# Will this change to a Trainium2 kernel pass its check?

The kernel runs 3 model parts in a row (swinl, vae, smol135) on the 8 cores of one Trainium2 chip. It is written with Tile and Bass and kept as a source tree under src/, which a build step joins into one file. The check builds it, runs it in the instruction-level simulator with the race detector on, and compares the outputs with a reference. The source before the change passes.

## The change

~~~diff
--- a/src/swinl/back.py
+++ b/src/swinl/back.py
@@ -3,22 +3,22 @@
 from src.swinl import ln2, mlp, oproj, out, plan
 from src.vae import plan as vae_plan
 def run(m, sent):
-    st, s, V = m.st, m.s, m.nc.vector
+    st, s = m.st, m.s
     st.wait("sp", sent)
     plan.chunks(m, ("down", 1), ("up", 2), ("down", 2), ("up", 3), ("down", 3))
     m.loads["c1"] = m.stream.send(vae_plan.conv(m, m.v.wc1, "c1"))
-    for g, batch in ((0, 0), (1, 0), (0, 1), (1, 1)):
-        oproj.heads(m, g, batch)
-    pipes.warm(m, 4, 4)
+    for g in range(2):
+        oproj.heads(m, g, 0)
+    pipes.warm(m, 4, 12)
     there = oproj.heads(m, 2, 0)
     st.wait("pe", m.late)
     late, i = consts.columns(m, 1, 5)
     i = st.pe(i)
-    later = oproj.heads(m, 2, 1)
+    for g in range(3):
+        later = oproj.heads(m, g, 1)
     m.projected = later[1]
-    st.wait("dve", there[1], i)
-    V.tensor_copy(m.c.vec1[:], late)
-    h2t, high = ln2.first(m, there)
+    h2t, high = ln2.first(m, there, late, i)
+    pipes.warm(m, 7, 5)
     low, tiles, gelus = mlp.run(m, h2t, high, later)
     m.nc.scalar.preload_act_table_set("sqrt_and_others")
     m.stat, read = out.stats(m, low)
@@ -33,6 +33,5 @@
     m.sent1 = exchange.over(m)
     plan.landed(m, "dve", plan.SEL)
     consts.rope(m)
-    st.wait("pe", gelus)
-    m.x2r = out.save_rest(m, mlp.rest(m, tiles))
+    m.rest = tiles
 
--- a/src/swinl/ln2.py
+++ b/src/swinl/ln2.py
@@ -2,13 +2,15 @@
 from src.common.api import ALU, BF16, IDENT
 from src.common.consts import column
 from src.swinl import oproj
-def first(m, there):
+def first(m, there, late, turned):
     s, st, V, S, P, n = m.s, m.st, m.nc.vector, m.nc.scalar, m.nc.tensor, 100
     (a, _), (b, _) = oproj.spots(m, 0)
     e = norms.token_stats(m, ((a, there[0]), (b, there[1])), s.st2[:n], s.mv2[:n])
     mean, rs = s.mv2[:n, 0:1], s.rs2[:n, 1:2]
     st.wait("act", e)
     e = st.act(norms.deviation(S, s.rs2[:n, 0:1], s.mv2[:n, 1:2], m.c.eps[:n, 0:1]))
+    st.wait("dve", turned)
+    V.tensor_copy(m.c.vec1[:], late)
     st.wait("dve", e)
     e = st.dve(m.nc.vector.reciprocal(rs, s.rs2[:n, 0:1]))
     st.wait("dve", e)
@@ -16,7 +18,6 @@
     low = st.dve(V.tensor_scalar(out=s.h2[:n, 0:384], in0=a, scalar1=mean, scalar2=rs, op0=ALU.subtract, op1=ALU.mult))
     st.wait("act", shift)
     high = st.act(S.activation(out=s.h2[:n, 384:768], in_=b, func=IDENT, scale=rs, bias=s.nb2[:n, :]))
-    S.preload_act_table_set("gelu_apprx_tanh_and_others")
     out = []
     for half, there in enumerate((low, high)):
         st.wait("pe", there)
@@ -31,6 +32,7 @@
             else:
                 i = S.activation(out=s.h2t[:, 3 + f, :], in_=spot(f), func=IDENT, scale=g, bias=b)
         out.append((st.dve, st.act)[half](i))
+    S.preload_act_table_set("gelu_apprx_tanh_and_others")
     return out, high
 def later(m, there):
     s, st, V, n = m.s, m.st, m.nc.vector, 64
--- a/src/swinl/mlp.py
+++ b/src/swinl/mlp.py
@@ -57,6 +57,7 @@
     return st.pe(i), tiles, done[-1]
 def rest(m, tiles):
     s = m.s
+    m.st.wait("pe", *m.loads["rest"])
     for u in range(HIDDEN):
         i = down(m, u, tiles[4:], s.hid, 4)
         if u == 1:
@@ -64,7 +65,7 @@
     return m.st.pe(i)
 def later_up(m, a, b, *there):
     s, st = m.s, m.st
-    st.wait("pe", m.h2tb, m.x2, m.x2r, *there)
+    st.wait("pe", m.h2tb, m.x2, *there)
     for u in range(a, b):
         i = up(m, u, m.bank[LATER[u // 8]][:, 64 * (u % 8) : 64 * (u % 8) + 64], s.h2tb, start=u % 8 == 0)
     return st.pe(i)
--- a/src/swinl/plan.py
+++ b/src/swinl/plan.py
@@ -23,7 +23,9 @@
 def up(m, c):
     return cut(m.s.wup[c][:], rows(m.ins["swinl_w_up"][:, 768 * c : 768 * c + 768]), 3)
 def down(m, c):
-    return cut(m.s.wdn[c][:], rows(m.ins["swinl_w_down"][768 * c : 768 * c + 768, :]), 3)
+    return cut(m.s.wdn[c][:, :, 0:512], rows(m.ins["swinl_w_down"][768 * c : 768 * c + 768, 0:512]), 2)
+def down_rest(m):
+    return [(m.s.wdn[c][:, :, 512:768], rows(m.ins["swinl_w_down"][768 * c : 768 * c + 768, 512:768])) for c in range(4)]
 def chunks(m, *names):
     for name, n in names:
         m.loads[name, n] = m.stream.send((up if name == "up" else down)(m, n))
--- a/src/vae/first.py
+++ b/src/vae/first.py
@@ -1,14 +1,15 @@
 from src.common import exchange, norms, pipes
-from src.swinl import mlp, out
-from src.vae import fold, gn, plan
+from src.swinl import mlp
+from src.swinl import plan as layer1
+from src.vae import gn, plan
 from src.vae.config import FIRST, N, NORM, TILES, WIDE, XS
 def run(m):
     v, st, V, S, P = m.v, m.st, m.nc.vector, m.nc.scalar, m.nc.tensor
     st.wait("sp", m.projected)
     m.biases = m.stream.send(plan.biases(m))
     st.wait("sp", m.sent1)
-    m.loads["k"] = m.stream.send(plan.attention(m, "k"), depth=4)
     m.loads["c2"] = m.stream.send(plan.conv(m, v.wc2, "c2"), depth=4)
+    m.loads["rest"] = m.stream.send(layer1.down_rest(m), depth=4)
     V.memset(v.s1[:, :, XS : XS + 1], 0.0)
     V.memset(v.s2[:, :, XS - 1 : XS], 0.0)
     spots = pipes.pairs(m, FIRST, XS - 1)
@@ -17,7 +18,7 @@
         P.matmul(spots[o], lhsT=v.ct[0:2, 128 * o : 128 * o + 128], rhs=m.c.ones[0:2, 0 : XS - 1], start=o % 2 == 0, stop=False, skip_group_check=True)
     scale = norms.group_scale(m, NORM, v.st1, (m.got["st1"], 16), "vae_g_r1", "vae_b_r1")
     S.preload_act_table_set("silu_and_others")
-    pipes.warm(m, 5, 12)
+    m.up1 = mlp.later_up(m, 0, 8)
     there = gn.activate(m, v.s1, lambda k: v.xs[:, :, k], WIDE, 2, scale, (m.got["tail"], 2), m.x2)
     done = pipes.conv(m, spots, v.wc1, v.s1, [(e, w) for e, w in zip(there, m.loads["c1"])])
     S.preload_act_table_set("sqrt_and_others")
@@ -30,8 +31,6 @@
         send.to_all(v.st2[:, send.r, :], v.sum2[:], m.got["st2"])
         send.finish()
     m.sent2 = exchange.over(m)
-    m.folded = fold.run(m, (2, 3))
-    m.yo = out.rows(m, 6, m.s.yo, out.tiles(m), m.x2, m.x2r)
-    m.up1 = mlp.later_up(m, 0, 8)
+    m.up2 = mlp.later_up(m, 8, 16)
     return spots
 
--- a/src/vae/fold.py
+++ b/src/vae/fold.py
@@ -1,7 +1,7 @@
 from src.common import pipes
 def run(m, banks):
     v, st = m.v, m.st
-    st.wait("pe", m.h2tb, *m.loads["k"])
+    st.wait("pe", *m.loads["k"])
     for n, bank in enumerate(banks):
         ps, e = pipes.flips(m, bank, [v.wk[:, c, 128 * e : 128 * e + 128] for e in (2 * n, 2 * n + 1) for c in range(4)])
         st.wait("dve", e)
--- a/src/vae/queries.py
+++ b/src/vae/queries.py
@@ -6,7 +6,7 @@
 from src.vae.config import ALL, NORM, SCALE, TILES
 def run(m, h):
     v, st, V, P = m.v, m.st, m.nc.vector, m.nc.tensor
-    st.wait("sp", m.sent4, m.conv2)
+    st.wait("sp", m.conv2, *((m.got[f"h{r}"], 2) for r in range(8)))
     m.stream.send(decode_plan.projections(m) + decode_plan.cache(m, "k", range(1, 6)) + decode_plan.cache(m, "v", range(6)) + decode_plan.out(m) + decode_plan.mlp(m))
     V.memset(v.one[0:1, :], 1.0)
     bias = st.dve(V.tensor_copy(v.bk[:], column(m, "vae_b_k", n=4)))
--- a/src/vae/second.py
+++ b/src/vae/second.py
@@ -1,23 +1,21 @@
 from src.common import exchange, norms, pipes
 from src.common.api import IDENT
-from src.smol135 import keys
 from src.smol135 import plan as decode_plan
-from src.swinl import mlp
-from src.vae import gn, plan
+from src.swinl import mlp, out
+from src.vae import fold, gn, plan
 from src.vae.config import ALL, HALO, N, NORM, SECOND, TAIL, TILES, WIDE, XS
 def run(m, first):
     v, st, V, S, P = m.v, m.st, m.nc.vector, m.nc.scalar, m.nc.tensor
     st.wait("sp", m.sent2)
-    m.loads["q"], m.loads["v"], m.loads["o"] = ([e] for e in m.stream.send(plan.attention(m, "q", "v", "o"), depth=4))
+    m.loads["k"], m.loads["q"], m.loads["v"], m.loads["o"] = ([e] for e in m.stream.send(plan.attention(m, "k", "q", "v", "o"), depth=4))
     m.loads["kn"] = m.stream.send(decode_plan.cache(m, "k", range(1)), depth=4)
     scale = norms.group_scale(m, NORM, v.st2, (m.got["st2"], 16), "vae_g_r2", "vae_b_r2")
     spots = pipes.pairs(m, SECOND, XS - 2)
-    st.wait("pe", *m.biases[2:], m.folded)
+    st.wait("pe", *m.biases[2:], m.h2tb)
     for o in range(TILES):
         P.matmul(spots[o], lhsT=v.b2[0:1, 128 * o : 128 * o + 128], rhs=m.c.ones[0:1, 0 : XS - 2], start=o % 2 == 0, stop=False, skip_group_check=True)
         P.matmul(spots[o], lhsT=m.c.eye, rhs=v.xs[:, HALO:XS, o], start=False, stop=False, skip_group_check=True)
     S.preload_act_table_set("silu_and_others")
-    m.up2 = mlp.later_up(m, 8, 16, m.yo)
     there = gn.activate(m, v.s2, lambda k: first[k], WIDE - 2, 1, scale)
     done = pipes.conv(m, spots, v.wc2, v.s2, [(e, w) for e, w in zip(there, m.loads["c2"])])
     S.preload_act_table_set("sqrt_and_others")
@@ -37,6 +35,9 @@
         send.finish()
     m.sent3 = exchange.over(m)
     m.conv2 = done[-1]
-    m.up3 = mlp.later_up(m, 16, 24)
-    keys.save(m, keys.turn(m, 0, (0, 1), m.loads["kn"][0]))
+    rest = mlp.rest(m, m.rest)
+    m.x2r = out.save_rest(m, rest)
+    fold.run(m, (0, 1))
+    m.yo = out.rows(m, 0, m.s.yo, out.tiles(m), m.x2, m.x2r)
+    m.up3 = mlp.later_up(m, 16, 24, m.x2r)
 
~~~

## Review

The warm matmuls in back.py now name banks 4 and 7, and fold imports pipes. Which bank columns do warm and flips in src/common/pipes.py write, and do they wait for earlier readers?

~~~text
$ cat -n src/common/pipes.py | sed -n '1,32p'
1	from src.common.api import BF16
2	def dense(m, spots, w, *sources):
3	    st, out = m.st, []
4	    for o in range(4):
5	        at = 0
6	        for src in sources:
7	            n = src.shape[2]
8	            for k in range(4):
9	                i = m.nc.tensor.matmul(spots[o][:, at : at + n], lhsT=w[:, k, 128 * o : 128 * o + 128], rhs=src[:, k, :], start=k == 0, stop=k == 3)
10	            at += n
11	        out.append(st.pe(i))
12	    return out
13	def pairs(m, banks, n):
14	    return [m.bank[banks[o // 2]][:, 256 * (o % 2) : 256 * (o % 2) + n] for o in range(4)]
15	def conv(m, spots, w, src, there):
16	    st, P, n, out = m.st, m.nc.tensor, spots[0].shape[1], []
17	    for k in range(4):
18	        st.wait("pe", *there[k])
19	        for o in range(4):
20	            for j in range(3):
21	                i = P.matmul(spots[o], lhsT=w[:, k, j, 128 * o : 128 * o + 128], rhs=src[:, k, j : j + n], start=False, stop=k == 3 and j == 2, skip_group_check=True)
22	            if k == 3 and o % 2:
23	                out.append(st.pe(i))
24	    return out
25	def flips(m, bank, blocks):
26	    ps = m.bank[bank][: blocks[0].shape[1]].bitcast(BF16)
27	    for n, block in enumerate(blocks):
28	        i = m.nc.tensor.transpose(out=ps[:, 128 * n : 128 * n + 128], in_=block, identity=m.c.eye)
29	    return ps[:, 0 : 128 * len(blocks)], m.st.pe(i)
30	def warm(m, bank, n, start=True):
31	    for _ in range(n):
32	        m.nc.tensor.matmul(m.bank[bank][:, 256:512], lhsT=m.c.eye, rhs=m.c.tab16[:], start=start, stop=True, skip_group_check=True)
~~~

The rest save and the output rows move to the end of second.run. Which tiles and banks do save_rest, rows and stats in src/swinl/out.py read and write, and on which engines?

~~~text
$ cat -n src/swinl/out.py | sed -n '1,29p'
1	from src.common.api import BF16, COPY
2	from src.common.cores import BLOCK, HALO
3	from src.vae import gn
4	def stats(m, there):
5	    s, st, V = m.s, m.st, m.nc.vector
6	    st.wait("dve", there)
7	    for k in range(4):
8	        i = V.bn_stats(out=s.st1[:, 6 * k : 6 * k + 6], in_=m.bank[6][:, 100 * k + HALO : 100 * k + HALO + BLOCK])
9	    read = st.dve(i)
10	    return gn.moments(m, s.st1[:], BLOCK, s.m2[:], s.sum[:], read), read
11	def save(m, there):
12	    m.st.wait("act", there)
13	    return m.st.act(m.nc.scalar.activation(out=m.v.xs[:, 0:100, :].rearrange("p t k -> p k t"), in_=m.bank[6][:, 0:400].rearrange("p (k t) -> p k t", k=4), func=COPY))
14	def save_rest(m, there):
15	    m.st.wait("act", there)
16	    return m.st.act(m.nc.scalar.activation(out=m.s.xr[:].rearrange("p k t -> p (k t)"), in_=m.bank[7][:, 0:200], func=COPY))
17	def rows(m, bank, out, tiles, *there, on="dve"):
18	    st, n = m.st, tiles[0].shape[1]
19	    ps = m.bank[bank][:n, 0:384].bitcast(BF16)
20	    st.wait("pe", *there)
21	    for f, tile in enumerate(tiles):
22	        i = m.nc.tensor.transpose(out=ps[:, 128 * f : 128 * f + 128], in_=tile, identity=m.c.eye)
23	    st.wait(on, st.pe(i))
24	    if on == "act":
25	        return st.act(m.nc.scalar.activation(out=out[:n, :], in_=ps, func=COPY))
26	    return st.dve(m.nc.vector.tensor_copy(out[:n, :], ps))
27	def tiles(m):
28	    own = slice(HALO, HALO + BLOCK)
29	    return [m.v.xs[:, own, f] for f in range(4)] + [m.s.xr[:, f, own] for f in range(2)]
~~~

The change removes keys.turn and keys.save from second.py. Which lines of src/ call keys?

~~~text
$ grep -rnE 'keys\.|"kn"|\bkn\b|later_up|m\.up[123]|m\.yo\b|m\.folded|m\.x2r|m\.sent4|m\.conv2|m\.h2tb' src
src/swinl/mlp.py:47:            m.h2tb = ln2.turn(m, h2b, x1b[1])
src/swinl/mlp.py:65:def later_up(m, a, b, *there):
src/swinl/mlp.py:67:    st.wait("pe", m.h2tb, m.x2, m.x2r, *there)
src/swinl/back.py:37:    m.x2r = out.save_rest(m, mlp.rest(m, tiles))
src/vae/first.py:33:    m.folded = fold.run(m, (2, 3))
src/vae/first.py:34:    m.yo = out.rows(m, 6, m.s.yo, out.tiles(m), m.x2, m.x2r)
src/vae/first.py:35:    m.up1 = mlp.later_up(m, 0, 8)
src/vae/queries.py:9:    st.wait("sp", m.sent4, m.conv2)
src/vae/queries.py:13:    hidden = mlp.later_gelu(m, (m.up1, m.up2, m.up3))
src/vae/fold.py:4:    st.wait("pe", m.h2tb, *m.loads["k"])
src/vae/normed.py:22:    m.sent4 = exchange.over(m)
src/vae/second.py:12:    m.loads["kn"] = m.stream.send(decode_plan.cache(m, "k", range(1)), depth=4)
src/vae/second.py:15:    st.wait("pe", *m.biases[2:], m.folded)
src/vae/second.py:20:    m.up2 = mlp.later_up(m, 8, 16, m.yo)
src/vae/second.py:39:    m.conv2 = done[-1]
src/vae/second.py:40:    m.up3 = mlp.later_up(m, 16, 24)
src/vae/second.py:41:    keys.save(m, keys.turn(m, 0, (0, 1), m.loads["kn"][0]))
src/common/arena.py:93:    m.d.name("kt", m.d.kn, m.d.kn)
src/smol135/attn.py:5:        turned[j] = keys.turn(m, j, banks, *there)
src/smol135/attn.py:7:        saved.append((j, keys.save(m, turned[j], on)))
src/smol135/plan.py:2:    t, src = (m.d.kn if n == "k" else m.d.vn), m.ins[f"smol135_{n}_past"]
src/smol135/prep.py:3:    st.wait("pool", m.up3, m.conv2)
src/smol135/keys.py:5:    return [(m.d.kt[:, j, a:b, :].rearrange("p t k -> p (t k)"), *pipes.flips(m, bank, [m.d.kn[:, j, t, :] for t in range(a, b)])) for a, b, bank in ((0, 8, banks[0]), (8, 11, banks[1]))]
~~~

The tail of second.run is where rest, save_rest, fold, rows and up3 now stand. Which lines of src/vae/second.py use banks 0 to 7 before that?

~~~text
$ cat -n src/vae/second.py | sed -n '1,41p'
1	from src.common import exchange, norms, pipes
2	from src.common.api import IDENT
3	from src.smol135 import keys
4	from src.smol135 import plan as decode_plan
5	from src.swinl import mlp
6	from src.vae import gn, plan
7	from src.vae.config import ALL, HALO, N, NORM, SECOND, TAIL, TILES, WIDE, XS
8	def run(m, first):
9	    v, st, V, S, P = m.v, m.st, m.nc.vector, m.nc.scalar, m.nc.tensor
10	    st.wait("sp", m.sent2)
11	    m.loads["q"], m.loads["v"], m.loads["o"] = ([e] for e in m.stream.send(plan.attention(m, "q", "v", "o"), depth=4))
12	    m.loads["kn"] = m.stream.send(decode_plan.cache(m, "k", range(1)), depth=4)
13	    scale = norms.group_scale(m, NORM, v.st2, (m.got["st2"], 16), "vae_g_r2", "vae_b_r2")
14	    spots = pipes.pairs(m, SECOND, XS - 2)
15	    st.wait("pe", *m.biases[2:], m.folded)
16	    for o in range(TILES):
17	        P.matmul(spots[o], lhsT=v.b2[0:1, 128 * o : 128 * o + 128], rhs=m.c.ones[0:1, 0 : XS - 2], start=o % 2 == 0, stop=False, skip_group_check=True)
18	        P.matmul(spots[o], lhsT=m.c.eye, rhs=v.xs[:, HALO:XS, o], start=False, stop=False, skip_group_check=True)
19	    S.preload_act_table_set("silu_and_others")
20	    m.up2 = mlp.later_up(m, 8, 16, m.yo)
21	    there = gn.activate(m, v.s2, lambda k: first[k], WIDE - 2, 1, scale)
22	    done = pipes.conv(m, spots, v.wc2, v.s2, [(e, w) for e, w in zip(there, m.loads["c2"])])
23	    S.preload_act_table_set("sqrt_and_others")
24	    for k in range(TILES):
25	        st.wait("dve", done[k // 2])
26	        i = V.bn_stats(out=v.st3l[:, 6 * k : 6 * k + 6], in_=spots[k][:, 0:N])
27	        if k % 2:
28	            e = st.dve(i)
29	            st.wait("act", e)
30	            for j in (k - 1, k):
31	                S.activation(out=v.xin[:, j, 0:N], in_=spots[j][:, 0:N], func=IDENT)
32	                m.xin = st.act(S.activation(out=v.xin[:, j, N:ALL], in_=spots[j][:, WIDE : WIDE + TAIL], func=IDENT))
33	    e = gn.moments(m, v.st3l[:], N, v.m2[:], v.sum3[:], e)
34	    st.wait("pool", e)
35	    for send in exchange.sends(m):
36	        send.to_all(v.st3[:, send.r, :], v.sum3[:], m.got["st3"])
37	        send.finish()
38	    m.sent3 = exchange.over(m)
39	    m.conv2 = done[-1]
40	    m.up3 = mlp.later_up(m, 16, 24)
41	    keys.save(m, keys.turn(m, 0, (0, 1), m.loads["kn"][0]))
~~~

The change drops the PE waits on m.folded and m.yo in second.py, and takes the calls that made these events out of first.py. Which lines of src/vae/first.py use banks before fold, and where does the statistics send stand?

~~~text
$ cat -n src/vae/first.py | sed -n '1,36p'
1	from src.common import exchange, norms, pipes
2	from src.swinl import mlp, out
3	from src.vae import fold, gn, plan
4	from src.vae.config import FIRST, N, NORM, TILES, WIDE, XS
5	def run(m):
6	    v, st, V, S, P = m.v, m.st, m.nc.vector, m.nc.scalar, m.nc.tensor
7	    st.wait("sp", m.projected)
8	    m.biases = m.stream.send(plan.biases(m))
9	    st.wait("sp", m.sent1)
10	    m.loads["k"] = m.stream.send(plan.attention(m, "k"), depth=4)
11	    m.loads["c2"] = m.stream.send(plan.conv(m, v.wc2, "c2"), depth=4)
12	    V.memset(v.s1[:, :, XS : XS + 1], 0.0)
13	    V.memset(v.s2[:, :, XS - 1 : XS], 0.0)
14	    spots = pipes.pairs(m, FIRST, XS - 1)
15	    st.wait("pe", *m.biases[:2])
16	    for o in range(TILES):
17	        P.matmul(spots[o], lhsT=v.ct[0:2, 128 * o : 128 * o + 128], rhs=m.c.ones[0:2, 0 : XS - 1], start=o % 2 == 0, stop=False, skip_group_check=True)
18	    scale = norms.group_scale(m, NORM, v.st1, (m.got["st1"], 16), "vae_g_r1", "vae_b_r1")
19	    S.preload_act_table_set("silu_and_others")
20	    pipes.warm(m, 5, 12)
21	    there = gn.activate(m, v.s1, lambda k: v.xs[:, :, k], WIDE, 2, scale, (m.got["tail"], 2), m.x2)
22	    done = pipes.conv(m, spots, v.wc1, v.s1, [(e, w) for e, w in zip(there, m.loads["c1"])])
23	    S.preload_act_table_set("sqrt_and_others")
24	    for k in range(TILES):
25	        st.wait("dve", done[k // 2])
26	        i = V.bn_stats(out=v.st2l[:, 6 * k : 6 * k + 6], in_=spots[k][:, 1 : 1 + N])
27	    e = gn.moments(m, v.st2l[:], N, v.m2[:], v.sum2[:], st.dve(i))
28	    st.wait("pool", e)
29	    for send in exchange.sends(m):
30	        send.to_all(v.st2[:, send.r, :], v.sum2[:], m.got["st2"])
31	        send.finish()
32	    m.sent2 = exchange.over(m)
33	    m.folded = fold.run(m, (2, 3))
34	    m.yo = out.rows(m, 6, m.s.yo, out.tiles(m), m.x2, m.x2r)
35	    m.up1 = mlp.later_up(m, 0, 8)
36	    return spots
~~~

The printed files name banks through constants and literals. Which values have FIRST and SECOND in the configs, and which lines of src/ use a bank, flips or fold?

~~~text
$ grep -rnE 'FIRST *=|SECOND *=|bank\[|bank =|flips\(|warm\(|fold\.run|pipes\.pairs|out\.rows|Banks\(|, *SECOND|FIRST, ' src
src/swinl/ln2.py:23:        spot = lambda f: m.bank[4 + half][:].bitcast(BF16)[:, 128 * f : 128 * f + n]
src/swinl/ln2.py:50:    spot = lambda f: m.bank[2][:].bitcast(BF16)[:, n * f : n * f + n]
src/swinl/mlp.py:36:    tiles = [m.bank[b][:, 100 * k : 100 * k + 100] for b, n in ((6, 4), (7, 2)) for k in range(n)]
src/swinl/mlp.py:43:        ps = m.bank[RING[u % 4]][:, 0:100]
src/swinl/mlp.py:69:        i = up(m, u, m.bank[LATER[u // 8]][:, 64 * (u % 8) : 64 * (u % 8) + 64], s.h2tb, start=u % 8 == 0)
src/swinl/mlp.py:76:        out.append(gelu(m, u, m.bank[LATER[u // 8]][:, 64 * (u % 8) : 64 * (u % 8) + 64], m.s.hidb))
src/swinl/mlp.py:80:    spots = [m.bank[LATER[0]][:, 64 * f : 64 * f + 64] for f in range(6)]
src/swinl/attn.py:6:    return m.bank[u % 4][:, 0:320]
src/swinl/attn.py:40:    ps = m.bank[4 + j][:].bitcast(BF16)
src/swinl/attn.py:45:            ps, col = m.bank[7][:].bitcast(BF16), col - 512
src/swinl/attn.py:55:    out, ps = s.pt[:, p % 4, j, first : first + n], m.bank[7 if dve else 4 + j][:].bitcast(BF16)[:, 0:n]
src/swinl/attn.py:69:                out = m.bank[bank][32 * i : 32 * i + 32, :]
src/swinl/attn.py:75:    m.nc.scalar.activation(out=m.s.ln[:], in_=m.bank[7][:, 0:320], func=LN).then_inc(l.act, 1)
src/swinl/attn.py:85:    V.tensor_tensor(out=s.mix[g][:], in0=m.bank[6][:, 0:320], in1=s.rec[:, g % 2, :], op=ALU.mult).then_inc(l.dve, 1)
src/swinl/back.py:12:    pipes.warm(m, 4, 4)
src/swinl/qkv.py:12:    bank = m.bank[PROJECT_BANK[name if name[0] == "V" else name[0]]]
src/swinl/qkv.py:18:            i = P.matmul(bank[:p, 0:384], lhsT=s.ht[:, f, 128 * t : 128 * t + p], rhs=s.wv[:, f, :], start=f == 0, stop=f == FEATS - 1)
src/swinl/qkv.py:21:            i = P.matmul(bank[:, 0:320], lhsT=w[:, f, 128 * n : 128 * n + 128], rhs=s.ht[:, f, :], start=f == 0, stop=f == FEATS - 1)
src/swinl/qkv.py:25:    bank = m.bank[PROJECT_BANK[name.upper() if name[0] == "v" else name[0].upper()]]
src/swinl/qkv.py:31:        q.activation(out=s.kt[:, n, :], in_=bank[:, 0:320], func=IDENT, bias=column(m, "swinl_b_k", n)).then_inc(l.act, 1)
src/swinl/qkv.py:33:        q.tensor_scalar(out=s.qt[:, n, :], in0=bank[:, 0:320], scalar1=column(m, "swinl_b_q", n), scalar2=SCALE, op0=ALU.add, op1=ALU.mult).then_inc(l.dve, 1)
src/swinl/qkv.py:36:        q.tensor_tensor(out=s.v[:p, n, :], in0=bank[:p, 0:384], in1=s.bv[:p, :], op=ALU.add).then_inc(l.dve, 1)
src/swinl/out.py:8:        i = V.bn_stats(out=s.st1[:, 6 * k : 6 * k + 6], in_=m.bank[6][:, 100 * k + HALO : 100 * k + HALO + BLOCK])
src/swinl/out.py:13:    return m.st.act(m.nc.scalar.activation(out=m.v.xs[:, 0:100, :].rearrange("p t k -> p k t"), in_=m.bank[6][:, 0:400].rearrange("p (k t) -> p k t", k=4), func=COPY))
src/swinl/out.py:16:    return m.st.act(m.nc.scalar.activation(out=m.s.xr[:].rearrange("p k t -> p (k t)"), in_=m.bank[7][:, 0:200], func=COPY))
src/swinl/out.py:19:    ps = m.bank[bank][:n, 0:384].bitcast(BF16)
src/swinl/ln1.py:38:            ps = m.bank[f][:, 0:160].bitcast(BF16)
src/swinl/ln1.py:48:        ps, g, b = m.bank[f][:, 0:160].bitcast(BF16), s.gb[:, 0, f : f + 1], s.gb[:, 1, f : f + 1]
src/swinl/oproj.py:4:    return [(m.bank[2 * batch + c][: TOKENS[batch], 0:384], slice(384 * c, 384 * c + 384)) for c in range(2)]
src/vae/first.py:4:from src.vae.config import FIRST, N, NORM, TILES, WIDE, XS
src/vae/first.py:14:    spots = pipes.pairs(m, FIRST, XS - 1)
src/vae/first.py:20:    pipes.warm(m, 5, 12)
src/vae/first.py:33:    m.folded = fold.run(m, (2, 3))
src/vae/first.py:34:    m.yo = out.rows(m, 6, m.s.yo, out.tiles(m), m.x2, m.x2r)
src/vae/queries.py:14:    spots = [m.bank[o][:, 0:ALL] for o in range(TILES)]
src/vae/queries.py:21:    row = m.bank[NORM][0:1, 0:ALL]
src/vae/config.py:5:FIRST, SECOND, NORM = (0, 1), (2, 3), 4
src/vae/rows.py:5:    ps = m.bank[bank][:N, 0:256].bitcast(BF16)
src/vae/fold.py:6:        ps, e = pipes.flips(m, bank, [v.wk[:, c, 128 * e : 128 * e + 128] for e in (2 * n, 2 * n + 1) for c in range(4)])
src/vae/attend.py:11:    ps, e = pipes.flips(m, ROWS[n], [v.ht[:, r, k, :] for r in (2 * n, 2 * n + 1) for k in range(4)])
(85 lines in all)
~~~

The lines showed that fold moves to banks 0 and 1 and that out.rows then takes bank 0 with waits on x2 and x2r, while the result of fold is dropped. Which engine reads the banks of fold in src/vae/fold.py, and does PE wait for it?

~~~text
$ cat -n src/vae/fold.py | sed -n '1,9p'
1	from src.common import pipes
2	def run(m, banks):
3	    v, st = m.v, m.st
4	    st.wait("pe", m.h2tb, *m.loads["k"])
5	    for n, bank in enumerate(banks):
6	        ps, e = pipes.flips(m, bank, [v.wk[:, c, 128 * e : 128 * e + 128] for e in (2 * n, 2 * n + 1) for c in range(4)])
7	        st.wait("dve", e)
8	        e = st.dve(m.nc.vector.tensor_copy(v.wkt[:, 2 * n : 2 * n + 2, :].rearrange("p e c -> p (e c)"), ps))
9	    return e
~~~

The grep found keys.turn and keys.save called in second.py and in src/smol135/attn.py. Which cache blocks does attn.py turn itself, and is block 0 among them after the change?

~~~text
$ cat -n src/smol135/attn.py | sed -n '1,27p'
1	from src.smol135 import keys, mix, project, rms, rope, scores
2	def run(m):
3	    d, turned, saved = m.d, {}, []
4	    def turn(j, banks, *there):
5	        turned[j] = keys.turn(m, j, banks, *there)
6	    def save(j, *on):
7	        saved.append((j, keys.save(m, turned[j], on)))
8	        return saved[-1][1]
9	    turn(1, (2, 3))
10	    turn(2, (6, 7))
11	    low = save(1, "act")
12	    e = project.tokens(m)
13	    as4 = lambda t: t.rearrange("p (r f b) -> p r f b", r=1, b=2)
14	    e = rms.run(m, 0, d.x[:].unsqueeze(1), "smol135_g_a", as4(d.h[:, 0:10]), e, fill=lambda: low.extend(save(1, "dve")))
15	    m.nc.scalar.preload_act_table_set("exp_and_others")
16	    turn(3, (4, 5))
17	    high = save(2, "dve", "act")
18	    raw, swap, vnew = project.project(m, 1, e)
19	    both = save(3, "dve", "act")
20	    turn(4, (2, 3), *low)
21	    turn(5, (6, 7), *high)
22	    e = rope.run(m, (4, 5), raw, swap, *both)
23	    low, high = save(4, "dve", "act"), save(5, "dve", "act")
24	    e = scores.scores(m, 0, 1, e, turned={4: low, 5: high})
25	    halves = scores.softmax(m, 0, (5, 4), e)
26	    e = mix.mix(m, 3, 4, halves, vnew)
27	    return mix.out(m, 5, e)
~~~

fold.py lines 7 and 8 show DVE copying each bank, and the change drops the event that fold returns, so out.rows on bank 0, with waits on x2 and x2r alone, stays open as a race; attn.py turns blocks 1 to 5, not 0. The first conv leaves its results in banks 0 and 1, which the activations of second.run read before fold overwrites them. Which engines read them in src/vae/gn.py, and does the returned list cover every read?

~~~text
$ cat -n src/vae/gn.py | sed -n '1,22p'
1	from src.common.api import ALU, AP, SILU
2	from src.swinl.plan import EDGE
3	from src.vae.config import TILES
4	def moments(m, stats, n, m2, out, there):
5	    st, V, h = m.st, m.nc.vector, stats.rearrange("p (k h s) -> p k h s", h=2, s=3)
6	    st.wait("dve", there)
7	    e = st.dve(V.tensor_tensor(out=m2, in0=h[:, :, :, 1], in1=h[:, :, :, 1], op=ALU.mult))
8	    st.wait("dve", e)
9	    e = st.dve(V.scalar_tensor_tensor(out=h[:, :, :, 2], in0=h[:, :, :, 2], scalar=2.0 / n, in1=m2, op0=ALU.mult, op1=ALU.add))
10	    st.wait("dve", e)
11	    return st.dve(V.tensor_tensor(out=out.rearrange("p (k c) -> p k c", c=2), in0=h[:, :, 0, 1:3], in1=h[:, :, 1, 1:3], op=ALU.add))
12	def activate(m, t, src, own, n, *there):
13	    st, v, V, S, w, out = m.st, m.v, m.nc.vector, m.nc.scalar, t.shape[2] - 1, []
14	    st.wait("act", *there)
15	    st.wait("dve", m.stream.event(EDGE))
16	    for k in range(TILES):
17	        e = st.act(S.activation(out=t[:, k, 0:w], in_=src(k), func=SILU, scale=v.sc[:, k : k + 1], bias=v.sh[:, k : k + 1]))
18	        st.wait("dve", e)
19	        row = t[:, k, :]
20	        ends = AP(row.tensor, row.offset, [row.ap[0], [own - n, 2], [1, n]])
21	        out.append(st.dve(V.tensor_tensor(out=ends, in0=ends, in1=m.c.edge[:].unsqueeze(2).broadcast_to([128, 2, n]), op=ALU.mult)))
22	    return out
~~~

gn.py shows each activation followed by a DVE step in the list that PE waits for, which covers banks 0 and 1. Does src/smol135/scores.py read cache block 0 as turned?

~~~text
$ cat -n src/smol135/scores.py | sed -n '1,41p'
1	from src.common import softmax as rows
2	from src.common.api import ALU, EXP, X, XY
3	from src.smol135.config import BLOCKS, COLS, PAIRS
4	def scores(m, cached, new, *there, turned):
5	    d, st, V, P = m.d, m.st, m.nc.vector, m.nc.tensor
6	    q = lambda j: d.qr[:, j // 3, 3 * (j % 3) : 3 * (j % 3) + 3, :].rearrange("p g c -> p (g c)")
7	    st.wait("pe", *there)
8	    for j in range(PAIRS):
9	        i = P.matmul(m.bank[new][0:2, COLS * j : COLS * j + COLS], lhsT=d.kr[:, j % 3, :], rhs=q(j), start=True, stop=True)
10	    e = st.pe(i)
11	    for j in range(PAIRS):
12	        st.wait("pe", *turned.get(j, ()))
13	        for t in range(BLOCKS):
14	            at = 36 * t + COLS * j
15	            i = P.matmul(m.bank[cached][:, at : at + COLS], lhsT=d.kt[:, j, t, :], rhs=q(j), start=True, stop=True)
16	    old = st.pe(i)
17	    st.wait("dve", e)
18	    e = st.dve(V.tensor_tensor(out=d.sc[0:2, BLOCKS, :], in0=m.bank[new][0:2, 0:36], in1=m.c.newmask[0:2, :], op=ALU.add))
19	    st.wait("dve", e)
20	    V.tensor_reduce(out=d.nx[0:2, :], in_=d.sc[0:2, BLOCKS, :].rearrange("p (j c) -> p j c", c=2), axis=X, op=ALU.max)
21	    st.wait("dve", old)
22	    e = st.dve(V.tensor_reduce(out=d.mx[:], in_=m.bank[cached][:, 0:396].rearrange("p (t j c) -> p j t c", t=BLOCKS, c=2), axis=XY, op=ALU.max))
23	    st.wait("dve", e)
24	    return st.dve(V.tensor_tensor(out=d.mx[0:2, :], in0=d.mx[0:2, :], in1=d.nx[0:2, :], op=ALU.max))
25	def softmax(m, cached, banks, there):
26	    d, st, V, S = m.d, m.st, m.nc.vector, m.nc.scalar
27	    top, e = rows.spread_max(m, d.mx[:], 18, banks, d.m18, d.dg, there)
28	    st.wait("dve", e)
29	    st.wait("dve", st.dve(V.tensor_copy(d.mb[:], top)))
30	    spread = lambda n: d.mb[:].unsqueeze(1).unsqueeze(3).broadcast_to([128, n, 18, 2])
31	    pairs = lambda t, n: t.rearrange("p (t j c) -> p t j c", t=n, c=2)
32	    ps, out = m.bank[cached][:, 0:396], []
33	    low = st.dve(V.tensor_tensor(out=d.sc[:, 0:6, :].rearrange("p t (j c) -> p t j c", c=2), in0=pairs(ps[:, 0:216], 6), in1=spread(6), op=ALU.subtract))
34	    V.tensor_tensor(out=d.sc[:, 6:11, :].rearrange("p t (j c) -> p t j c", c=2), in0=pairs(ps[:, 216:396], 5), in1=spread(5), op=ALU.subtract)
35	    new = d.sc[:, 11:12, :].rearrange("p t (j c) -> p t j c", c=2)
36	    high = st.dve(V.tensor_tensor(out=new, in0=new, in1=spread(1), op=ALU.subtract))
37	    for h, there in enumerate((low, high)):
38	        st.wait("act", there)
39	        out.append(st.act(S.activation(out=d.e[:, 6 * h : 6 * h + 6, :], in_=d.sc[:, 6 * h : 6 * h + 6, :], func=EXP)))
40	    S.preload_act_table_set("sqrt_and_others")
41	    return out
~~~

The keys grep matched "keys.", kn and a few event names, so another way of turning block 0 could be missed. Which lines of src/vae/attend.py wait, use banks or name keys, including those that may turn block 0?

~~~text
$ grep -rnE 'wait\(|bank|keys|import|turn' src/vae/attend.py
1:from src.common import pipes, softmax
2:from src.common.api import ALU, BF16, COPY, IDENT
3:from src.common.consts import column
4:from src.swinl import mlp
5:from src.swinl import out as layer1
6:from src.swinl.config import HIDDEN
7:from src.vae.config import ALL, N, TILES
12:    return e, v.hn[:N, 2 * n : 2 * n + 2, :].rearrange("p r c -> p (r c)"), ps
15:    st.wait("act", mlp.later_down(m, hidden, 0, HIDDEN))
16:    yb = st.act(S.activation(out=m.s.yb[:].rearrange("p f t -> p (f t)"), in_=m.bank[mlp.LATER[0]][:, 0:384], func=COPY))
18:    st.wait("pe", q2)
19:    scores, turned, best = [m.bank[b][:ALL, 0:384] for b in SCORES], [], []
23:            st.wait("pe", (m.got[f"h{r}"], 2))
27:        turned += [rows_of_h(m, n) for n in (2 * c, 2 * c + 1)]
30:        st.wait("dve", e)
32:    st.wait("dve", st.dve(best[1]))
36:        e, out, ps = turned[n]
38:            st.wait("dve", e)
40:    st.wait("act", top)
41:    st.wait("pe", m.yob)
44:        st.wait("pe", e)
45:        ps = m.bank[TURNED[c]][:N, 0 : 2 * ALL].bitcast(BF16)
48:        st.wait("dve", st.pe(i))
52:        e, out, ps = turned[n]
53:        st.wait("act", e)
55:    st.wait("pe", *rows)
56:    sums = m.bank[SUMS][:, 0:ALL]
59:    st.wait("dve", st.pe(i))
61:    here = [m.bank[b][:, 0:ALL] for b in HERE]
65:        st.wait("dve", st.pe(i), rec)
67:    st.wait("pe", ph, *m.loads["v"])
68:    spots = [m.bank[b][:, 0:ALL] for b in (7, 5, 0, 1)]
72:        st.wait(("dve", "act")[o % 2], e)
77:    st.wait("pe", *mix, *m.loads["o"])
79:        st.wait("dve", e)
81:    return yt
~~~

scores.py lines 11 to 15 read d.kt for every pair j, block 0 included; attend.py showed no keys call. attend.py line 23 also waits for each h at 2, so the new SP wait asks for that count. Does the check stop at the unguarded reuse of bank 0 between fold and out.rows?

## Verdict

1. The change moves rest, save_rest, fold and the output rows behind the second convolution. Fold now gets banks (0, 1), and out.rows gets bank 0.
2. Before, fold used banks 2 and 3, rows used bank 6, and second.py line 15 made PE wait for m.folded. Now the event that fold returns is dropped.
3. In fold.py, PE transposes eight blocks of 128 into each bank, and DVE copies each bank to v.wkt (line 8). PE does not wait for either copy. In out.py lines 19 to 22, rows then transposes into bank 0, columns 0:384, after waits on m.x2 and m.x2r alone. m.x2r is an ACT step that waits for the rest matmuls, so it does not cover the DVE copy. PE can overwrite bank 0 while DVE reads it: a data race.
4. Earlier reads of banks 0 and 1 are closed by gn.py lines 17 to 21 and the waits in pipes.conv. The count 2 for h matches attend.py line 23.
5. Second fault: keys.turn for block 0 is removed, attn.py turns blocks 1 to 5, and scores.py reads block 0, so values would be wrong. The race is likely raised in the simulation, before outputs are compared.

Forecast: data race.

## The check

~~~text
tile_stack_swinl_vae_smol135.py: 44 modules, 1630 lines
E   concourse.bass_interp.WorkerRaceCondition: Worker process crashed during simulation: 1 (exit code 1), 2 (exit code 1), 3 (exit code 1), 4 (exit code 1), 5 (exit code 1), 6 (exit code 1), 7 (exit code 1), 8 (exit code 1)
E   Worker 1 raised bass_rust.PsumBankConflict: PSUM bank conflict (core 0): DVE READ(bank0) and the earlier PE WRITE(bank0) both use PSUM bank 0, partitions 0-31, and nothing orders them: the earlier instruction is PE instruction #972 and engine DVE is only synchronized with PE instructions through #961. Two engines may not access one 2048-byte PSUM bank within the same 32-partition quadrant at the same time, reads included and whether or not their bytes overlap (here partitions 0-95 on PE and 0-127 on DVE): the bank is one single-ported RAM per partition and the hardware does not arbitrate. On trn2 the NEFF runs to completion and NRT reports TRAINIUM_NC_ERROR_TYPE_PSUM_COLLISION (NRT_EXEC_COMPLETED_WITH_ERR, code 1004), a colliding read can return corrupted data and a colliding Activation or DVE write is mostly dropped; measured for every pairing of a PE write, an Activation read or write and a DVE read or write in one block, clean across quadrants and across banks. Order the two with a semaphore wait, or put them on different banks. (neuron-cc's scheduler fences such pairs, in a p
E   Prior Instruction I-6270 :  PE Matmult out=[dt.bfloat16@bank0_set+256:[[1024, 96], [1, 128]]] in=[dt.bfloat16@timed_kernel/c_tab16_95_set:[[256, 128], [1, 128]], dt.bfloat16@timed_kernel/v_xs_106_set+10:[[472, 128], [4, 96]]] start_tensor_calc=True stop_tensor_calc=True is_transpose=True tile_size=(128, 128) tile_position=(0, 0)  layer=timed_kernel
E   Current Instruction I-6256 : DVE TensorCopy wait:S[a_pe]>=104 out=[dt.bfloat16@timed_kernel/v_wkt_142_set:[[2048, 128], [1, 1024]]] in=[dt.bfloat16@bank0_set:[[1024, 128], [1, 1024]]]  update:S[a_dve]++1 layer=timed_kernel
E   Prior WRITE AP: PhysicalAccessPattern(ap=[[1024, 96], [1, 128]], offset=256, dtype=dt.bfloat16, dynamic_ap_info=None, memref='bank0', memsetref='bank0_set', shape_register=None, bass_ap=None)
E   Current READ AP: PhysicalAccessPattern(ap=[[1024, 128], [1, 1024]], offset=0, dtype=dt.bfloat16, dynamic_ap_info=None, memref='bank0', memsetref='bank0_set', shape_register=None, bass_ap=None)
E   Prior Instruction Traceback:
E     File "test_sim_stack_swinl_vae_smol135.py", line 1161, in test_tile_stack_swinl_vae_smol135
E       _rtest()
E     File "test_sim_stack_swinl_vae_smol135.py", line 867, in test_tile_stack_swinl_vae_smol135
E       _ret = tile_stack_swinl_vae_smol135_kernel(tc, ins, outs)
E     File "src/main.py:21, in tile_stack_swinl_vae_smol135_kernel
E       schedule__run(tc, ins, outs)
E     File "src/schedule.py:26, in schedule__run
E       schedule__layers(m)
E     File "src/schedule.py:40, in schedule__layers
E       schedule__section(m, 0, "layers", schedule__through_vae)
E     File "src/schedule.py:31, in schedule__section
E       stages(m)
E     File "src/schedule.py:53, in schedule__through_vae
E       vae_second__run(m, vae_first__run(m))
E     File "src/vae/second.py:41, in vae_second__run
E       m.yo = swinl_out__rows(m, 0, m.s.yo, swinl_out__tiles(m), m.x2, m.x2r)
E     File "src/swinl/out.py:22, in swinl_out__rows
E       i = m.nc.tensor.transpose(out=ps[:, 128 * f : 128 * f + 128], in_=tile, identity=m.c.eye)
E   Current Instruction Traceback:
E     File "test_sim_stack_swinl_vae_smol135.py", line 1161, in test_tile_stack_swinl_vae_smol135
E       _rtest()
E     File "test_sim_stack_swinl_vae_smol135.py", line 867, in test_tile_stack_swinl_vae_smol135
E       _ret = tile_stack_swinl_vae_smol135_kernel(tc, ins, outs)
E     File "src/main.py:21, in tile_stack_swinl_vae_smol135_kernel
E       schedule__run(tc, ins, outs)
E     File "src/schedule.py:26, in schedule__run
E       schedule__layers(m)
E     File "src/schedule.py:40, in schedule__layers
E       schedule__section(m, 0, "layers", schedule__through_vae)
E     File "src/schedule.py:31, in schedule__section
E       stages(m)
E     File "src/schedule.py:53, in schedule__through_vae
E       vae_second__run(m, vae_first__run(m))
...
E       vae_fold__run(m, (0, 1))
E     File "src/vae/fold.py:8, in vae_fold__run
E       e = st.dve(m.nc.vector.tensor_copy(v.wkt[:, 2 * n : 2 * n + 2, :].rearrange("p e c -> p (e c)"), ps))
E   (The other workers' errors are in this exception's `raised`, and on stderr.)
1 failed
~~~

## Finding the cause

The check confirmed the race: the PE transpose of out.rows writes bank 0 in quadrants that the DVE copy of fold.py line 8 still reads. The order in second.py lets PE run on. Does a PE wait for the last fold copy cure it, with the lost turn of block 0 put back so that values can agree?

PsumBankConflict on bank 0: the DVE TensorCopy of src/vae/fold.py line 8 reads it while the PE transpose of src/swinl/out.py line 22 writes it. The change calls fold.run(m, (0, 1)) and then out.rows(m, 0, ...), and drops the event that fold returns. PE waits in out.rows for m.x2 and m.x2r, and neither covers the DVE copy. The patch hands that event to out.rows; it is the second DVE copy, so it covers banks 0 and 1. A second fault, not reached by this run, should be cured as well: the change dropped the turn of cache block 0, which src/smol135/attn.py does not make (its calls name 1 to 5) and src/smol135/scores.py line 15 reads. The turn comes back in banks 0 and 1 behind m.yo, the DVE step that reads bank 0.

~~~diff
--- a/src/vae/second.py
+++ b/src/vae/second.py
@@ -1,5 +1,6 @@
 from src.common import exchange, norms, pipes
 from src.common.api import IDENT
+from src.smol135 import keys
 from src.smol135 import plan as decode_plan
 from src.swinl import mlp, out
 from src.vae import fold, gn, plan
@@ -37,7 +38,8 @@
     m.conv2 = done[-1]
     rest = mlp.rest(m, m.rest)
     m.x2r = out.save_rest(m, rest)
-    fold.run(m, (0, 1))
-    m.yo = out.rows(m, 0, m.s.yo, out.tiles(m), m.x2, m.x2r)
+    folded = fold.run(m, (0, 1))
+    m.yo = out.rows(m, 0, m.s.yo, out.tiles(m), m.x2, m.x2r, folded)
     m.up3 = mlp.later_up(m, 16, 24, m.x2r)
+    keys.save(m, keys.turn(m, 0, (0, 1), m.yo, m.loads["kn"][0]))
 
~~~

The bank 0 conflict should go, because PE waits for both fold copies before the rows and for the rows copy before the turn. The restored turn should give the decode layer its block 0. The check likely passes; a fault elsewhere that the first race hid remains possible.

~~~text
tile_stack_swinl_vae_smol135.py: 44 modules, 1632 lines
Relative error of output 0 in the simulator: 3.999e-03
Relative error of output 1 in the simulator: 4.591e-03
Relative error of output 2 in the simulator: 5.544e-03
1 passed
~~~

The fix was run again with one part left out at a time (lines of the changed kernel):
- src/vae/second.py:3: needed; without it: E   NameError: name 'keys' is not defined
- src/vae/second.py:40: needed; without it: E   concourse.bass_interp.WorkerRaceCondition: Worker process crashed during simulation: 1 (exit code 1), 2 (exit code 1), 3 (exit code 1), 4 (exit code 1), 5 (exit code 1), 6 (exit code 1), 7 (exit c
- src/vae/second.py:43: needed; without it: E   AssertionError: relative error 5.019056e-02 > 2e-2 in output 2

## Why

In src/vae/second.py the change calls fold.run on banks 0 and 1, drops the event it returns, and then calls out.rows on bank 0. The DVE copy in src/vae/fold.py line 8 reads bank 0 into v_wkt, while the PE transposes in src/swinl/out.py line 22 write that bank behind waits on m.x2 and m.x2r alone. The check reported PsumBankConflict for this pair. The patch that handed the fold event to out.rows passed; with that part left out, a WorkerRaceCondition came back. A second fault was the lost turn of cache block 0: with the restored turn left out, output 2 had a relative error of 5.019056e-02, above 2e-2. To carry away: the fold banks held where PE waited for fold's last DVE copy before its next write there, and bank 0 failed where that event was dropped.

Read before the verdict: src/common/pipes.py:1-32, src/swinl/out.py:1-29, src/vae/second.py:1-41, src/vae/first.py:1-36, src/vae/fold.py:1-9, src/smol135/attn.py:1-27, src/vae/gn.py:1-22, src/smol135/scores.py:1-41.
